# Will this change to a Trainium2 kernel pass its check?

The kernel runs 3 model parts in a row (tinystar, lstm, stablelm) on the 8 cores of one Trainium2 chip. It is written with Tile and Bass and kept as a source tree under src/, which a build step joins into one file. The check builds it, runs it in the instruction-level simulator with the race detector on, and compares the outputs with a reference. The source before the change passes.

## The change

~~~diff
--- a/src/common/order.py
+++ b/src/common/order.py
@@ -28,6 +28,7 @@
 class Section:
     def __init__(self, lanes, name):
         self.lanes, self.name, self.keys, self.credits, self.arrivals = lanes, name, {}, {}, {}
+        self.ends, self.hands = {}, []
         self.pe, self.act, self.dve, self.pool, self.sp = lanes.pe, lanes.act, lanes.dve, lanes.pool, lanes.sp
     def _all(self):
         return [self.pe, self.act, self.dve, self.pool, self.sp, *self.lanes.dmas]
@@ -37,8 +38,10 @@
         self.guard = self.lanes.tc.tile_critical(name=self.name, done=self.keys)
         self.guard.__enter__()
         return self
-    def done(self, lane, *tensors, at=None):
-        self.keys.setdefault((lane.sem, lane.n if at is None else at), []).extend(t[:] for t in tensors)
+    def done(self, lane, *tensors):
+        self.ends.setdefault(lane, {}).update((t.name, t) for t in tensors)
+    def hand(self, lane, *tensors, skip=0):
+        self.hands.append((lane, lane.n + skip, tensors))
     def give(self, what, lane, n=None):
         self.credits.setdefault(what, []).append((lane, lane.n if n is None else n))
     def claim(self, lane, *what):
@@ -55,8 +58,10 @@
         return n
     def __exit__(self, *args):
         if args[0] is None:
+            for lane, n, tensors in self.hands:
+                self.keys.setdefault((lane.sem, min(n, lane.n)), []).extend(t[:] for t in tensors)
             for lane in self._all():
                 if lane.n:
-                    self.keys.setdefault((lane.sem, lane.n), [])
+                    self.keys.setdefault((lane.sem, lane.n), []).extend(t[:] for t in self.ends.get(lane, {}).values())
         return self.guard.__exit__(*args)
 
--- a/src/common/stream.py
+++ b/src/common/stream.py
@@ -9,7 +9,7 @@
     def __init__(self, tensors):
         self.tensors, self.put, self.got = tensors, 0, 0
     def free(self, s, *tensors):
-        s.done(s.pe, *tensors)
+        s.hand(s.pe, *tensors)
         for t in tensors:
             s.give(t.name, s.pe)
     def load(self, view):
@@ -37,7 +37,7 @@
             s.claim(s.sp, *load.names)
             for out, in_ in load.copies:
                 s.load(lane, out, in_)
-            s.done(lane, load.tensor)
+            s.hand(lane, load.tensor)
             s.arrivals.setdefault(load.tensor.name, []).append((lane, lane.n))
             self.sent += 1
 
--- a/src/lstm/cell.py
+++ b/src/lstm/cell.py
@@ -23,7 +23,8 @@
                              skip_group_check=True)
         last = nc.tensor.matmul(out, lhsT=p.b_in[:, q * P:(q + 1) * P], rhs=c.ones[:, 0:len(steps) * SEQS], start=False, stop=False,
                                 skip_group_check=True)
-    s.done(s.pe, p.w_in, p.b_in, p.xs[i], c.ones, arena.pairs[i % 2], at=s.pe.mark(last))
+    s.pe.mark(last)
+    s.done(s.pe, p.w_in, p.b_in, p.xs[i], c.ones, arena.pairs[i % 2])
 def back(s, arena, p, i, t, state):
     nc, gates = s.lanes.nc, gates_of(arena, i)
     for q in (IN, FORGET, OUT, CELL):
@@ -33,8 +34,8 @@
                                     stop=k == KT - 1, skip_group_check=True)
             if q == IN and k == 0:
                 first = s.pe.mark(last)
-    s.done(s.pe, p.w_back, arena.pairs[i % 2], at=s.pe.mark(last))
-    return first, s.pe.n
+    s.done(s.pe, p.w_back, arena.pairs[i % 2])
+    return first, s.pe.mark(last)
 def advance(s, arena, p, i, t, ready):
     nc, gates = s.lanes.nc, gates_of(arena, i)
     view = gates.rearrange("p (q n) -> p q n", n=PITCH)[:, :, t * SEQS:(t + 1) * SEQS]
@@ -43,6 +44,7 @@
     sig = s.act.mark(nc.scalar.activation(p.gate[:, 0:3, :], view[:, 0:3, :], Act.Sigmoid))
     tan = s.act.mark(nc.scalar.activation(p.gate[:, CELL, :], view[:, CELL, :], Act.Tanh))
     s.give(("gates", i % 2), s.act, tan)
+    s.hand(s.act, arena.pairs[i % 2])
     s.dve.wait(s.act, sig)
     s.dve.mark(nc.vector.tensor_tensor(p.prod[:, 1, :], p.gate[:, FORGET, :], old[:], Alu.mult))
     s.dve.wait(s.act, tan)
@@ -52,8 +54,8 @@
     s.act.wait(s.dve, n)
     n = s.act.mark(nc.scalar.activation(p.prod[:, 0, :], new[:], Act.Tanh))
     s.dve.wait(s.act, n)
-    s.done(s.act, p.prod, new)
+    s.hand(s.act, p.gate, p.prod, new)
     s.dve.mark(nc.vector.tensor_tensor(p.send[t][:], p.gate[:, OUT, :], p.prod[:, 0, :], Alu.mult))
-    s.done(s.dve, p.gate, p.prod, p.send[t], *p.cell)
-    s.done(s.act, p.gate, arena.pairs[i % 2])
+    s.hand(s.dve, p.send[t])
+    s.hand(s.dve, p.gate, p.prod, *p.cell, skip=1)
 
--- a/src/lstm/plan.py
+++ b/src/lstm/plan.py
@@ -21,8 +21,9 @@
         self.w_own = const.take("ls_w_own", [P, KT, P], BF16)
         self.b_in = const.take("ls_b_in", [1, 4 * P], BF16)
         self.b_own = const.take("ls_b_own", [P, 1], F32)
-        self.w_in = arena.region("ring").take("ls_w_in", [P, KT, 4 * P], BF16)
-        self.w_back = arena.region("ring", skip=9 * 1024).take("ls_w_back", [P, KT, 4 * P], BF16)
+        raw = arena.region("raw")
+        self.w_in = raw.take("ls_w_in", [P, KT, 4 * P], BF16)
+        self.w_back = raw.take("ls_w_back", [P, KT, 4 * P], BF16)
         self.h0 = [arena.region("ring", skip=(8 + 9 * i) * 1024).take(f"ls_h0{i}", [SEQS, HID // 2], BF16) for i in range(2)]
         late = arena.region("ring", skip=62 * 1024)
         self.c0 = late.take("ls_c0", [SEQS, P], BF16)
--- a/src/lstm/project.py
+++ b/src/lstm/project.py
@@ -23,7 +23,8 @@
     s.give(bank, s.act, s.act.mark(nc.scalar.copy(p.y1[i][:].rearrange("p t u -> p (t u)"), ps)))
     s.done(s.pe, p.w_own, p.state[i], p.yt, c.ident, arena.pairs[bank // 2])
     s.done(s.dve, p.yt, p.b_own, p.xown, arena.pairs[bank // 2])
-    s.done(s.act, p.y1[i], arena.pairs[bank // 2])
+    s.hand(s.act, p.y1[i])
+    s.done(s.act, arena.pairs[bank // 2])
 def first_rows(s, arena, c, p, bank):
     nc = s.lanes.nc
     ps = arena.bank16(bank)[:, 0:P]
@@ -32,5 +33,5 @@
     s.dve.wait(s.pe, n)
     s.give(bank, s.dve, s.dve.mark(nc.vector.tensor_copy(p.first[:], ps)))
     s.done(s.pe, p.yt)
-    s.done(s.dve, p.first)
+    s.hand(s.dve, p.first)
 
--- a/src/schedule.py
+++ b/src/schedule.py
@@ -23,9 +23,9 @@
     w_q, w_k, w_v, w_o = stablelm_load.weights(ins, sl)
     slots = ts.slots.tensors
     w_back, w_in, h0a, h0b, c0, *rest = lstm_load.loads(ins, c, ls)
-    start = [w_v.over(slots[6]), w_in.over(slots[0]), w_back.over(slots[1]), h0a.over(slots[0]), h0b.over(slots[1]), c0.over(slots[6]), *rest]
+    start = [c0.over(slots[6]), *rest, w_v.over(slots[6]), h0a.over(slots[0]), w_q.over(slots[0]), h0b.over(slots[1]), w_k.over(slots[1])]
     wkv, w_q1, w_o1 = second[:3]
-    return [*first, *keys[0], *keys[1], wkv, w_q1, w_o1, *second[3:9], w_q, w_k, *keys[2], *keys[3], *second[9:], *keys[4], *start,
+    return [*first, *keys[0], *keys[1], wkv, w_q1, w_o1, *second[3:9], w_back, w_in, *keys[2], *keys[3], *second[9:], *keys[4], *start,
             *(half for pair in keys[5:] for half in pair), *values, w_o]
 def run(tc, ins, outs):
     nc = tc.nc
--- a/src/stablelm/attend.py
+++ b/src/stablelm/attend.py
@@ -120,5 +120,6 @@
         s.dve.wait(s.pe, n)
         s.dve.mark(nc.vector.tensor_copy(p.mixt[half][:].rearrange("p u b -> p (u b)"), out))
         s.done(s.pe, p.m1, p.stack, p.mixb, self.c.ident, *self.arena.pairs[0:2])
-        s.done(s.dve, p.mix32, p.mixb, p.mixt[half], p.stat, p.qkv, *self.arena.pairs[0:2])
+        s.hand(s.dve, p.mixt[half])
+        s.done(s.dve, p.mix32, p.mixb, p.stat, p.qkv, *self.arena.pairs[0:2])
 
--- a/src/stablelm/plan.py
+++ b/src/stablelm/plan.py
@@ -1,7 +1,7 @@
 from src.common.types import BF16, F32, P
 from src.stablelm.config import BATCH, CHUNK, GROUPS, HALF, HEADS, KT, OWN, PER, ROT, RUN
 KB = 1024
-VALUES = (("ring", 18 * KB), ("ring", 27 * KB), ("ring", 36 * KB), ("ring", 45 * KB), ("raw", 0), ("raw", 8 * KB), ("ring", 54 * KB), ("ring", 0))
+VALUES = (("ring", 18 * KB), ("ring", 27 * KB), ("ring", 36 * KB), ("ring", 45 * KB), ("raw", 0), ("ring", 0), ("ring", 54 * KB), ("raw", 8 * KB))
 class Plan:
     def __init__(self, arena):
         const = arena.region("const", skip=14 * KB + 512)
@@ -13,9 +13,7 @@
         self.stack = const.take("sl_stack", [P, OWN // HEADS], BF16)
         self.place = const.take("sl_place", [P, PER], F32)
         self.quarter = const.take("sl_quarter", [P, GROUPS], F32)
-        raw = arena.region("raw")
-        self.w = [raw.take(f"sl_w{n}", [P, KT, OWN], BF16) for n in "qk"]
-        self.w.append(arena.region("ring", skip=54 * KB).take("sl_wv", [P, KT, OWN], BF16))
+        self.w = [arena.region("ring", skip=skip * KB).take(f"sl_w{n}", [P, KT, OWN], BF16) for n, skip in (("q", 0), ("k", 9), ("v", 54))]
         self.w_o = arena.region("ring", skip=9 * KB).take("sl_w_o", [P, KT, OWN], BF16)
         keys = arena.region("keys")
         self.keys = [keys.take(f"sl_k{i}", [P, CHUNK, RUN], BF16) for i in range(BATCH // CHUNK)]
--- a/src/tinystar/project.py
+++ b/src/tinystar/project.py
@@ -26,7 +26,8 @@
     n = chain(s, out, lambda k: p.wkv[l][:, k, :], p, tiles)
     s.dve.wait(s.pe, n)
     s.dve.mark(s.lanes.nc.vector.tensor_scalar(p.kv[:], out, p.vec[l][:, B_KV:B_KV + 1], None, Alu.add))
-    s.done(s.dve, p.kv, arena.pairs[0])
+    s.hand(s.dve, p.kv)
+    s.done(s.dve, arena.pairs[0])
     s.done(s.pe, p.wkv[l], arena.pairs[0])
 def queries(s, arena, p, l, w, tiles):
     nc = s.lanes.nc
~~~

## Review

The change rewrites how a Section reports finished tensors and moves the LSTM and StableLM weights. What does src/common/order.py hold in full, in particular mark, wait, done, give, claim and the exit code?

~~~text
$ cat -n src/common/order.py | sed -n '1,75p'
1	class Lane:
2	    def __init__(self, engine, sem):
3	        self.engine, self.sem, self.n, self.seen = engine, sem, 0, {}
4	    def mark(self, inst, by=1):
5	        inst.then_inc(self.sem, by)
6	        self.n += by
7	        return self.n
8	    def wait(self, other, n):
9	        if n > self.seen.get(other, 0):
10	            self.engine.wait_ge(other.sem, n)
11	            self.seen[other] = n
12	    def wait_self(self):
13	        self.wait(self, self.n)
14	class Lanes:
15	    def __init__(self, tc):
16	        nc = tc.nc
17	        self.tc, self.nc = tc, nc
18	        self.pe = Lane(nc.tensor, tc.alloc_semaphore("lane_pe"))
19	        self.act = Lane(nc.scalar, tc.alloc_semaphore("lane_act"))
20	        self.dve = Lane(nc.vector, tc.alloc_semaphore("lane_dve"))
21	        self.pool = Lane(nc.gpsimd, tc.alloc_semaphore("lane_pool"))
22	        self.sp = Lane(nc.sync, None)
23	        self.dmas = []
24	    def dma(self, name):
25	        lane = Lane(None, self.tc.alloc_semaphore(name))
26	        self.dmas.append(lane)
27	        return lane
28	class Section:
29	    def __init__(self, lanes, name):
30	        self.lanes, self.name, self.keys, self.credits, self.arrivals = lanes, name, {}, {}, {}
31	        self.pe, self.act, self.dve, self.pool, self.sp = lanes.pe, lanes.act, lanes.dve, lanes.pool, lanes.sp
32	    def _all(self):
33	        return [self.pe, self.act, self.dve, self.pool, self.sp, *self.lanes.dmas]
34	    def __enter__(self):
35	        for lane in self._all():
36	            lane.n, lane.seen = 0, {}
37	        self.guard = self.lanes.tc.tile_critical(name=self.name, done=self.keys)
38	        self.guard.__enter__()
39	        return self
40	    def done(self, lane, *tensors, at=None):
41	        self.keys.setdefault((lane.sem, lane.n if at is None else at), []).extend(t[:] for t in tensors)
42	    def give(self, what, lane, n=None):
43	        self.credits.setdefault(what, []).append((lane, lane.n if n is None else n))
44	    def claim(self, lane, *what):
45	        for one in what:
46	            for other, n in self.credits.pop(one, ()):
47	                lane.wait(other, n)
48	    def arrived(self, lane, tensor):
49	        for dma, n in self.arrivals.get(tensor.name, ()):
50	            lane.wait(dma, n)
51	    def load(self, lane, out, in_, *tensors, engine=None):
52	        n = lane.mark((engine or self.lanes.nc.sync).dma_start(out=out, in_=in_), 16)
53	        if tensors:
54	            self.done(lane, *tensors)
55	        return n
56	    def __exit__(self, *args):
57	        if args[0] is None:
58	            for lane in self._all():
59	                if lane.n:
60	                    self.keys.setdefault((lane.sem, lane.n), [])
61	        return self.guard.__exit__(*args)
~~~

The diff touches src/common/stream.py. How does that file queue loads, free slots, and decide which load waits for which credit?

~~~text
$ cat -n src/common/stream.py | sed -n '1,60p'
1	RING = 10
2	class Load:
3	    def __init__(self, tensor, *copies):
4	        self.tensor, self.copies, self.names = tensor, copies, [tensor.name]
5	    def over(self, *tensors):
6	        self.names += [t.name for t in tensors]
7	        return self
8	class Slots:
9	    def __init__(self, tensors):
10	        self.tensors, self.put, self.got = tensors, 0, 0
11	    def free(self, s, *tensors):
12	        s.done(s.pe, *tensors)
13	        for t in tensors:
14	            s.give(t.name, s.pe)
15	    def load(self, view):
16	        self.put += 1
17	        t = self.tensors[(self.put - 1) % len(self.tensors)]
18	        return Load(t, (t[:], view))
19	    def halves(self, low, high):
20	        load = self.load(low)
21	        half = load.tensor.shape[0] // 2
22	        return Load(load.tensor, (load.tensor[0:half], low), (load.tensor[half:], high))
23	    def take(self):
24	        self.got += 1
25	        return self.tensors[(self.got - 1) % len(self.tensors)]
26	class Stream:
27	    def __init__(self, lanes):
28	        self.lanes = lanes
29	        self.rings = [lanes.dma(f"ring{i}") for i in range(RING)]
30	        self.loads, self.sent = [], 0
31	    def add(self, loads):
32	        self.loads += loads
33	    def pump(self, s, n=1):
34	        for load in self.loads[self.sent:self.sent + n]:
35	            lane = self.rings[self.sent % RING]
36	            s.sp.wait(lane, lane.n)
37	            s.claim(s.sp, *load.names)
38	            for out, in_ in load.copies:
39	                s.load(lane, out, in_)
40	            s.done(lane, load.tensor)
41	            s.arrivals.setdefault(load.tensor.name, []).append((lane, lane.n))
42	            self.sent += 1
~~~

order.py shows credits popped by claim and turned into waits. The diff reorders loads in src/schedule.py. What is the full load order there and in which order do the layers run against it?

~~~text
$ cat -n src/schedule.py | sed -n '1,80p'
1	from src.common.arena import Arena
2	from src.common.consts import Consts
3	from src.common.exchange import Exchange
4	from src.common.order import Lanes, Section
5	from src.common.stream import Stream
6	from src.duet import Duet
7	from src.outputs import PARTS, Outputs
8	from src.lstm import load as lstm_load
9	from src.lstm.config import STEPS
10	from src.lstm.plan import Plan as LstmPlan
11	from src.stablelm import load as stablelm_load
12	from src.stablelm.keys import Keys
13	from src.stablelm.plan import Plan as StablelmPlan
14	from src.tinystar import layers as tinystar
15	from src.tinystar import load as tinystar_load
16	from src.tinystar.plan import Plan as TinystarPlan
17	SENDS = 2 + STEPS + STEPS + 1 + PARTS + STEPS // 2 + 2 + 1
18	def all_loads(ins, c, ts, ls, sl):
19	    first, second = tinystar_load.loads(ins, ts, 0), tinystar_load.loads(ins, ts, 1)
20	    halves = stablelm_load.cache(sl.keys, ins["stablelm_k_past"], 2)
21	    keys = [halves[i:i + 2] for i in range(0, len(halves), 2)]
22	    values = stablelm_load.cache(sl.values, ins["stablelm_v_past"], 2)
23	    w_q, w_k, w_v, w_o = stablelm_load.weights(ins, sl)
24	    slots = ts.slots.tensors
25	    w_back, w_in, h0a, h0b, c0, *rest = lstm_load.loads(ins, c, ls)
26	    start = [w_v.over(slots[6]), w_in.over(slots[0]), w_back.over(slots[1]), h0a.over(slots[0]), h0b.over(slots[1]), c0.over(slots[6]), *rest]
27	    wkv, w_q1, w_o1 = second[:3]
28	    return [*first, *keys[0], *keys[1], wkv, w_q1, w_o1, *second[3:9], w_q, w_k, *keys[2], *keys[3], *second[9:], *keys[4], *start,
29	            *(half for pair in keys[5:] for half in pair), *values, w_o]
30	def run(tc, ins, outs):
31	    nc = tc.nc
32	    arena, lanes = Arena(nc), Lanes(tc)
33	    ts, ls, sl = TinystarPlan(arena), LstmPlan(arena), StablelmPlan(arena)
34	    outputs = Outputs(nc, outs)
35	    c = Consts(lanes, arena)
36	    stream = Stream(lanes)
37	    stream.add(all_loads(ins, c, ts, ls, sl))
38	    keys = Keys(lanes, arena, c, sl)
39	    buffers = [*(t[:] for t in (*ts.kvall, *ls.xt, *ls.state, sl.x, *sl.mixall, sl.y2all)), *outputs.buffers()]
40	    vectors = lanes.dma("sl_vectors")
41	    with Exchange(tc, SENDS, buffers) as exchange:
42	        def between():
43	            with Section(lanes, "sl_small") as s:
44	                stablelm_load.small(s, ins, sl, vectors)
45	        def before_last():
46	            with Section(lanes, "sl_columns") as s:
47	                stablelm_load.columns(s, arena, c, sl, 4)
48	        tinystar.run(lanes, arena, c, ts, stream, exchange, ins, between, before_last, keys)
49	        Duet(lanes, arena, c, ls, sl, keys, stream, exchange).run(ts.x, outputs)
50	    nc.sync.dma_start(out=outs[2][:, :], in_=sl.y2all[:].rearrange("b r n -> b (r n)"))
~~~

schedule.py line 49 hands the run to Duet. In which order does src/duet.py enter sections, pump the stream, and interleave LSTM steps with StableLM work?

~~~text
$ cat -n src/duet.py | sed -n '1,80p'
1	from src.common import norm
2	from src.common.order import Section
3	from src.lstm import cell, project, start, steps
4	from src.stablelm import attend, heads, load, output
5	class Duet:
6	    def __init__(self, lanes, arena, c, ls, sl, keys, stream, exchange):
7	        self.lanes, self.arena, self.c, self.ls, self.sl, self.stream, self.exchange = lanes, arena, c, ls, sl, stream, exchange
8	        self.keys = keys
9	        self.own = [lanes.dma(f"own{i}") for i in range(5)]
10	    def turn(self, n):
11	        return lambda s: self.keys.turn(s, n)
12	    def pump(self, n):
13	        return lambda s: self.stream.pump(s, n)
14	    def drive(self, i, quarters, step=(0, 1)):
15	        return lambda s: cell.drive(s, self.arena, self.c, self.ls, i, quarters, step)
16	    def second_drive(self, s):
17	        s.pe.wait(s.dve, 2)
18	        self.drive(0, range(4), (1,))(s)
19	    def by_step(self, n):
20	        return lambda s: s.give(("inputs", n // 2), s.dve, cell.by_step(s, s.dve, self.ls, n // 2, n % 2))
21	    def own_inputs(self, i):
22	        def piece(s):
23	            s.sp.wait(s.dve, s.dve.n)
24	            project.own_columns(s, self.c, self.ls, i, self.own[i])
25	        return piece
26	    def project(self, i):
27	        return lambda s: project.pair(s, self.arena, self.c, self.ls, i, 7)
28	    def first_rows(self, s):
29	        project.first_rows(s, self.arena, self.c, self.ls, 6)
30	    def statistics(self, s):
31	        heads.statistics(s, self.sl)
32	        load.own_input(s, self.c, self.sl, self.own[4])
33	    def turned(self, s):
34	        heads.turned(s, self.arena, self.c, self.sl)
35	    def qkv(self, part):
36	        return lambda s: heads.project(s, self.arena, self.c, self.sl, part)
37	    def spread(self, s):
38	        n = heads.rotate(s, self.sl)
39	        heads.spread(s, self.arena, self.c, self.sl, n)
40	    def pieces(self):
41	        low, high = (0, 1), (2, 3)
42	        return (
43	            (self.pump(1), self.second_drive, self.own_inputs(0), self.by_step(2), self.by_step(3), self.drive(1, low), self.turn(1)),
44	            (self.pump(1), self.own_inputs(1), self.drive(1, high), self.turn(3)),
45	            (self.pump(1), self.project(0), self.first_rows, self.by_step(4), self.by_step(5), self.drive(2, low), self.turn(2)),
46	            (self.pump(1), self.own_inputs(2), self.drive(2, high), self.statistics, self.by_step(6), self.by_step(7), self.turn(3)),
47	            (self.pump(1), self.own_inputs(3), self.turned, self.drive(3, low), self.turn(2)),
48	            (self.pump(1), self.drive(3, high), self.qkv(0)),
49	            (self.pump(1), self.qkv(1), self.project(1), self.turn(1)),
50	            (self.pump(1), self.qkv(2), self.project(2)),
51	        )
52	    def sends(self):
53	        ls, sl, gather = self.ls, self.sl, self.exchange.gather
54	        inputs = lambda n: lambda: start.send_inputs(ls, self.exchange, n)
55	        tokens = lambda n: lambda: self.outputs.tokens(self.exchange, ls, n)
56	        rows = lambda i: lambda: self.outputs.rows(self.exchange, ls, i)
57	        return ((inputs(4), inputs(5)), (inputs(6), inputs(7)), (lambda: gather(sl.x[:], ls.first[:]),), (tokens(0), tokens(1)),
58	                (tokens(2), tokens(3), rows(0)), (tokens(4), tokens(5)), (tokens(6), tokens(7), rows(1)), (rows(2),))
59	    def run(self, x, outputs):
60	        self.outputs = outputs
61	        lanes, arena, c, ls, sl = self.lanes, self.arena, self.c, self.ls, self.sl
62	        start.turned(lanes, arena, c, ls, x, self.exchange)
63	        start.start_state(lanes, arena, c, ls)
64	        with Section(lanes, "wait") as s:
65	            self.keys.turn(s, 5)
66	        for n, (pieces, sends) in enumerate(zip(self.pieces(), self.sends())):
67	            steps.run(lanes, arena, c, ls, n, self.exchange, pieces, sends)
68	            if n == 3:
69	                norm.power(lanes, c, sl)
70	        with Section(lanes, "last_rows") as s:
71	            self.stream.pump(s, len(self.stream.loads) - self.stream.sent)
72	            self.keys.turn(s, 32 - self.keys.next)
73	            self.spread(s)
74	            self.project(3)(s)
75	        outputs.rows(self.exchange, ls, 3)
76	        outputs.store(0)
77	        with Section(lanes, "decode") as s:
78	            d = attend.Decode(s, arena, c, sl)
79	            d.prepare()
80	            for g in range(4):
~~~

duet.py lines 40 to 51 show one load pumped per step, drives of w_in through step 5 and qkv parts in steps 5 to 7. How does src/lstm/steps.py order the recurrent part and the pieces inside each section, and the sends after it?

~~~text
$ cat -n src/lstm/steps.py | sed -n '1,24p'
1	from src.common.order import Section
2	from src.lstm import cell
3	def run(lanes, arena, c, p, n, exchange, pieces, after):
4	    i, t = divmod(n, 2)
5	    with Section(lanes, f"step{n}") as s:
6	        if n == 0:
7	            state = p.h0t
8	            first, ready = cell.back(s, arena, p, 0, 0, state)
9	            for k in range(2):
10	                cell.by_step(s, s.dve, p, 0, k)
11	            s.pe.wait(s.dve, 1)
12	            cell.drive(s, arena, c, p, 0, range(4), (0,))
13	            first = ready = s.pe.n
14	        else:
15	            state = p.state[(n - 1) // 2]
16	            first, ready = cell.back(s, arena, p, i, t, state[:, (n - 1) % 2])
17	        s.done(s.pe, state)
18	        cell.advance(s, arena, p, i, t, ready)
19	        s.sp.wait(s.pe, first)
20	        for piece in pieces:
21	            piece(s)
22	    exchange.gather(p.state[i][:, t], p.send[t][:])
23	    for piece in after:
24	        piece()
~~~

cell.py is changed to mark ends and hands separately. What are the marks, waits and returned counts in src/lstm/cell.py before the change, and which count does back return?

~~~text
$ cat -n src/lstm/cell.py | sed -n '1,58p'
1	from src.common.types import P, Act, Alu
2	from src.lstm.config import CELL, FORGET, FT, IN, KT, OUT, PER, PITCH, SEQS
3	def gates_of(arena, i):
4	    return arena.bank(2 * (i % 2), 2)
5	def fold(s, p):
6	    both = p.w_in[:, 0:2, :]
7	    s.dve.mark(s.lanes.nc.vector.tensor_tensor(both, both, p.w_in[:, FT:KT, :], Alu.add))
8	    s.done(s.dve, p.w_in)
9	def by_step(s, lane, p, i, t):
10	    src = p.xt[2 * i + t]
11	    view = src[:].rearrange("p r (f b) -> p f b r", f=FT)
12	    do = {s.dve: s.lanes.nc.vector.tensor_copy, s.act: s.lanes.nc.scalar.copy, s.pool: s.lanes.nc.gpsimd.tensor_copy}[lane]
13	    n = lane.mark(do(p.xs[i][:, t].rearrange("p f (b r) -> p f b r", r=8), view))
14	    s.done(lane, p.xs[i], src)
15	    return n
16	def drive(s, arena, c, p, i, quarters, steps=(0, 1)):
17	    nc, gates = s.lanes.nc, gates_of(arena, i)
18	    s.claim(s.pe, ("inputs", i), ("gates", i % 2))
19	    for q in quarters:
20	        out = gates[:, q * PITCH + steps[0] * SEQS:q * PITCH + (steps[-1] + 1) * SEQS]
21	        for k in range(FT):
22	            nc.tensor.matmul(out, lhsT=p.w_in[:, k, q * P:(q + 1) * P], rhs=p.xs[i][:, steps[0]:steps[-1] + 1, k, :], start=i > 0 and q % 2 == 0 and k == 0, stop=False,
23	                             skip_group_check=True)
24	        last = nc.tensor.matmul(out, lhsT=p.b_in[:, q * P:(q + 1) * P], rhs=c.ones[:, 0:len(steps) * SEQS], start=False, stop=False,
25	                                skip_group_check=True)
26	    s.done(s.pe, p.w_in, p.b_in, p.xs[i], c.ones, arena.pairs[i % 2], at=s.pe.mark(last))
27	def back(s, arena, p, i, t, state):
28	    nc, gates = s.lanes.nc, gates_of(arena, i)
29	    for q in (IN, FORGET, OUT, CELL):
30	        at = q * PITCH + t * SEQS
31	        for k in range(KT):
32	            last = nc.tensor.matmul(gates[:, at:at + SEQS], lhsT=p.w_back[:, k, q * P:(q + 1) * P], rhs=state[:, k, :], start=i + t == 0 and q % 2 == 0 and k == 0,
33	                                    stop=k == KT - 1, skip_group_check=True)
34	            if q == IN and k == 0:
35	                first = s.pe.mark(last)
36	    s.done(s.pe, p.w_back, arena.pairs[i % 2], at=s.pe.mark(last))
37	    return first, s.pe.n
38	def advance(s, arena, p, i, t, ready):
39	    nc, gates = s.lanes.nc, gates_of(arena, i)
40	    view = gates.rearrange("p (q n) -> p q n", n=PITCH)[:, :, t * SEQS:(t + 1) * SEQS]
41	    old, new = p.cell[t], p.cell[1 - t]
42	    s.act.wait(s.pe, ready)
43	    sig = s.act.mark(nc.scalar.activation(p.gate[:, 0:3, :], view[:, 0:3, :], Act.Sigmoid))
44	    tan = s.act.mark(nc.scalar.activation(p.gate[:, CELL, :], view[:, CELL, :], Act.Tanh))
45	    s.give(("gates", i % 2), s.act, tan)
46	    s.dve.wait(s.act, sig)
47	    s.dve.mark(nc.vector.tensor_tensor(p.prod[:, 1, :], p.gate[:, FORGET, :], old[:], Alu.mult))
48	    s.dve.wait(s.act, tan)
49	    s.dve.mark(nc.vector.tensor_tensor(p.prod[:, 0, :], p.gate[:, IN, :], p.gate[:, CELL, :], Alu.mult))
50	    s.dve.wait_self()
51	    n = s.dve.mark(nc.vector.tensor_tensor(new[:], p.prod[:, 0, :], p.prod[:, 1, :], Alu.add))
52	    s.act.wait(s.dve, n)
53	    n = s.act.mark(nc.scalar.activation(p.prod[:, 0, :], new[:], Act.Tanh))
54	    s.dve.wait(s.act, n)
55	    s.done(s.act, p.prod, new)
56	    s.dve.mark(nc.vector.tensor_tensor(p.send[t][:], p.gate[:, OUT, :], p.prod[:, 0, :], Alu.mult))
57	    s.done(s.dve, p.gate, p.prod, p.send[t], *p.cell)
58	    s.done(s.act, p.gate, arena.pairs[i % 2])
~~~

Which lines of src/tinystar pass pump counts?

~~~text
$ grep -rnE 'loads|pump|between|before_last|keys\.turn' src/tinystar
src/tinystar/layers.py:3:def run(lanes, arena, c, p, stream, exchange, ins, between, before_last, keys):
src/tinystar/layers.py:14:            between()
src/tinystar/layers.py:16:            before_last()
src/tinystar/start.py:39:        stream.pump(s, 2)
src/tinystar/ffn.py:44:def run(lanes, arena, c, p, l, cached, stream, loads):
src/tinystar/ffn.py:50:        stream.pump(s, loads[0])
src/tinystar/ffn.py:64:        stream.pump(s, loads[1])
src/tinystar/attend.py:135:def run(lanes, arena, c, p, l, stream, loads):
src/tinystar/attend.py:140:        stream.pump(s, loads)
src/tinystar/load.py:42:    loads = [p.slots.load(view("tinystar_w_q")), p.slots.halves(w_o[0], w_o[1])]
src/tinystar/load.py:43:    return loads + [p.slots.load(up[:, :, b * D:(b + 1) * D]) for b in range(4)] + [p.slots.load(down[b]) for b in range(4)]
src/tinystar/load.py:44:def loads(ins, p, l):
~~~

schedule.py line 25 unpacks w_back, w_in, h0a, h0b, c0 and a rest. Which loads does src/lstm/load.py return, and in which order?

~~~text
$ cat -n src/lstm/load.py | sed -n '1,18p'
1	import concourse.bass as bass
2	from src.common.stream import Load
3	from src.common.types import P
4	from src.lstm.config import GATES, HID
5	def gate_columns(pid, w, src):
6	    view = src.rearrange("(k p) (g c u) -> p g c k u", p=P, g=4, c=8)
7	    return Load(w, *((w[:, :, q * P:(q + 1) * P], view[:, g, bass.ds(pid, 1), :, :].rearrange("p c k u -> p (c k) u")) for q, g in enumerate(GATES)))
8	def own(pid, view):
9	    return view[:, bass.ds(pid, 1)]
10	def loads(ins, c, p):
11	    bias = ins["lstm_b_in"].rearrange("(o g c u) -> o g c u", o=1, g=4, c=8)
12	    b_in = Load(p.b_in, *((p.b_in[:, q * P:(q + 1) * P], bias[:, g, bass.ds(c.pid, 1), :].rearrange("o c u -> o (c u)")) for q, g in enumerate(GATES)))
13	    c0 = own(c.pid, ins["lstm_c0"].rearrange("b (c u) -> b c u", c=8)).rearrange("b c u -> b (c u)")
14	    b_row = own(c.pid, ins["lstm_b_o"].rearrange("(o c n) -> o c n", o=1, c=8)).rearrange("o c n -> o (c n)")
15	    w_own = own(c.pid, ins["lstm_w_o"].rearrange("(k p) (c u) -> p c k u", p=P, c=8)).rearrange("p c k u -> p (c k) u")
16	    h0 = [Load(t, (t[:], ins["lstm_h0"][:, i * HID // 2:(i + 1) * HID // 2])) for i, t in enumerate(p.h0)]
17	    return [gate_columns(c.pid, p.w_back, ins["lstm_w_back"]), gate_columns(c.pid, p.w_in, ins["lstm_w_in"]), *h0, Load(p.c0, (p.c0[:], c0)),
18	            Load(p.b_row, (p.b_row[:], b_row)), b_in, Load(p.w_own, (p.w_own[:], w_own))]
~~~

The earlier grep showed pump calls at lines 50 and 64 of src/tinystar/ffn.py. In what order do the frees, credits and pumps fall inside the out and ffn sections?

~~~text
$ cat -n src/tinystar/ffn.py | sed -n '1,70p'
1	from src.common import norm
2	from src.common.order import Section
3	from src.common.types import P, Act, Alu
4	from src.tinystar.config import B_M, B_UP, D, EPS, FFN, G_M, HALF, KT
5	from src.tinystar.project import normed
6	UP_BANKS = (4, 5, 0, 1, 4, 5)
7	def residual(s, arena, c, p, l, lhs, weights, row, ready):
8	    nc, n = s.lanes.nc, 6 * len(weights)
9	    for h in range(2):
10	        cols, out = slice(h * HALF, (h + 1) * HALF), arena.bank(2 + h)[:, 0:HALF]
11	        for k in range(n):
12	            ready(k)
13	            s.arrived(s.pe, weights[k // 6])
14	            nc.tensor.matmul(out, lhsT=lhs[:, k, :], rhs=weights[k // 6][:, k % 6, cols], start=k == 0, stop=False)
15	        bias = p.rows[l][:, row + cols.start:row + cols.stop]
16	        m = s.pe.mark(nc.tensor.matmul(out, lhsT=c.ones[:, 0:P], rhs=bias, start=False, stop=True))
17	        s.dve.wait(s.pe, m)
18	        s.dve.mark(nc.vector.tensor_tensor(p.x[h][:], p.x[h][:], out, Alu.add))
19	        s.dve.wait_self()
20	        s.dve.mark(nc.vector.bn_stats(p.st[:, h, :], p.x[h][:]))
21	def up(s, arena, p, l, weights, tiles):
22	    nc, groups = s.lanes.nc, []
23	    for g, bank in enumerate(UP_BANKS):
24	        s.claim(s.pe, bank)
25	        if g >= 4:
26	            s.pe.wait(s.act, groups[g - 4])
27	        for i in range(4):
28	            t = 4 * g + i
29	            w = weights[t // 6][:, :, t % 6::6]
30	            for k in range(KT):
31	                s.pe.wait(*tiles[k])
32	                last = nc.tensor.matmul(arena.bank(bank)[:, i * P:(i + 1) * P], lhsT=w[:, k, :], rhs=p.ht[:, k, :], start=k == 0, stop=k == KT - 1)
33	            if i == 3 or t % 6 == 5:
34	                n = s.pe.mark(last)
35	            if t % 6 == 5:
36	                p.slots.free(s, weights[t // 6])
37	        s.act.wait(s.pe, n)
38	        for i in range(4):
39	            t = 4 * g + i
40	            n = s.act.mark(nc.scalar.activation(p.hid[:, t, :], arena.bank(bank)[:, i * P:(i + 1) * P], Act.Gelu_apprx_tanh,
41	                                                bias=p.vec[l][:, B_UP + t:B_UP + t + 1]))
42	        groups.append(n)
43	    return groups
44	def run(lanes, arena, c, p, l, cached, stream, loads):
45	    pairs = arena.pairs
46	    with Section(lanes, f"out{l}") as s:
47	        w_o = p.slots.take()
48	        residual(s, arena, c, p, l, p.mix, [w_o], 0, lambda k: None)
49	        p.slots.free(s, w_o)
50	        stream.pump(s, loads[0])
51	        norm.finish_stats(s, p, EPS)
52	        s.done(s.pe, p.mix, p.rows[l], c.ones, pairs[1])
53	        s.done(s.dve, pairs[1], *p.x)
54	    norm.power(lanes, c, p)
55	    with Section(lanes, f"ffn{l}") as s:
56	        if l:
57	            cached.turn(s, 3, (s.act,))
58	        tiles = normed(s, arena, c, p, l, G_M, B_M)
59	        s.done(s.dve, p.mv, p.xn)
60	        ups = [p.slots.take() for _ in range(4)]
61	        groups = up(s, arena, p, l, ups, tiles)
62	        s.done(s.pe, p.ht, p.xn, pairs[0], pairs[2], pairs[3])
63	        s.done(s.act, p.ht, p.hid, p.vec[l], pairs[0], pairs[2], pairs[3])
64	        stream.pump(s, loads[1])
65	        downs = [p.slots.take() for _ in range(4)]
66	        residual(s, arena, c, p, l, p.hid, downs, D, lambda k: s.pe.wait(s.act, groups[k // 4]))
67	        p.slots.free(s, *downs)
68	        s.done(s.pe, p.hid, p.rows[l], pairs[1], c.ident, c.ones)
69	        norm.finish_stats(s, p, EPS)
70	        s.done(s.dve, p.ht, p.vec[l], pairs[1], pairs[3], *p.x)
~~~

order.py line 37 passes the keys to tile_critical as done. Which lines under docs explain the done keys of a critical section?

~~~text
$ grep -rnE 'done=|`done`|done keys?|tile_critical.*done' docs
(library or docs, not printed)
~~~

ffn.py frees w_o (line 49) before the pump of line 50 and the up blocks (line 36) before the pump of line 64, and the down blocks (line 67) after it; the pump counts come from elsewhere. src/tinystar/load.py lines 42 and 43 show ten slot loads per layer. Which pump counts does src/tinystar/layers.py pass to each section?

~~~text
$ cat -n src/tinystar/layers.py | sed -n '1,17p'
1	from src.tinystar import attend, ffn, project, start
2	from src.tinystar.config import E, LAYERS
3	def run(lanes, arena, c, p, stream, exchange, ins, between, before_last, keys):
4	    gap, vectors = start.run(lanes, arena, c, p, stream, ins)
5	    for l in range(LAYERS):
6	        project.run(lanes, arena, c, p, l, keys)
7	        exchange.gather(p.kvall[l][:], p.kv[:])
8	        if l == 0:
9	            start.later(lanes, arena, c, p, ins, gap, vectors)
10	        attend.run(lanes, arena, c, p, l, stream, (7, 12)[l])
11	        if l == 0:
12	            start.second_vectors(lanes, arena, c, p)
13	            lanes.nc.gpsimd.memset(p.qt[E:E + 1, :, :], 0.0)
14	            between()
15	        else:
16	            before_last()
17	        ffn.run(lanes, arena, c, p, l, keys, stream, ((1, 8), (1, 12))[l])
~~~

02-tile.md was pointed to at lines 118 to 160; start.py line 39 and layers.py lines 10 to 17 give pumps 2, 7, 1, 8, 12, 1, 12. What do those lines of the page say of overlapping placed tensors?

~~~text
$ cat -n docs/trainium-docs/programming-models/02-tile.md | sed -n '118,165p'
(library or docs, not printed)
~~~

src/common/norm.py and src/stablelm/keys.py were not read. Does the check agree that the moved weights and the later done counts stay ordered?

## Verdict

1. The change puts w_in and w_back in raw, w_q and w_k in ring slots 0 and 1, swaps two value places, moves done to each lane's final count and adds hand.
2. Pumps 2+7+1+8+12+1+12=43 (start.py 39, layers.py 10 and 17) load indices 0 to 42 before the steps; w_back and w_in (24, 25) go in attend1, indices 31 to 42 in ffn1 after up. The claims by c0, h0a and h0b of slots 6, 0 and 1 precede w_v, w_q and w_k on SP.
3. Eight step pumps end at index 50, so v4 over w_in, v5 over w_q, v7 over w_back and w_o over w_k go in last_rows. Their readers sit in earlier sections; by 02-tile.md, Tile orders at the edges of a section with `done=` the accesses to tensors that alloc_sbuf_tensor_at put on shared bytes under different names. h0a at ring 8 KB and c0 at 62 KB lie outside the 8 KB tiles.
4. Early release weighs most. hand keeps the old counts, except ACT on the gate pair, now at tan, and the DVE hand with skip: cell.py 43 and 44 are the gate pair's ACT reads. The skip only delays.
5. Later done counts could block: step pieces need gathers of earlier steps, so no cycle was found. Unread norm.py and keys.py lines stay open, with low weight.
6. Likely passes.

Forecast: passes.

## The check

~~~text
tile_stack_tinystar_lstm_stablelm.py: 33 modules, 1512 lines
Relative error of output 0 in the simulator: 4.693e-03
Relative error of output 1 in the simulator: 4.977e-03
Relative error of output 2 in the simulator: 6.113e-03
1 passed
~~~

## What the pass rests on

The check passed, with relative errors of 4.693e-03, 4.977e-03 and 6.113e-03, which agrees with the forecast but does not show why. This patch drops the claims on slot 0 from h0a and w_q in src/schedule.py. Does the SP queue then overwrite Tinystar's third up block in ffn1 before its tensor engine reads end?

The change places w_q at ring 0 and keeps h0a at ring 8 KB, both inside Tinystar slot 0. Both are pumped in ffn1, where layer 1's third up block is read from that slot. By 02-tile.md, Tile does not make one instruction of a section's body wait for another of the same body, so the claim on slots[0], which makes SP wait for the tensor engine count given by free, guards those reads. Without it the slot claims that SP has made in ffn1 by then cover just slots 5 and 6, freed earlier, and the loads of h0a and w_q likely conflict with the matmul reads of ts_w0.

~~~diff
--- a/src/schedule.py
+++ b/src/schedule.py
@@ -23,7 +23,7 @@
     w_q, w_k, w_v, w_o = stablelm_load.weights(ins, sl)
     slots = ts.slots.tensors
     w_back, w_in, h0a, h0b, c0, *rest = lstm_load.loads(ins, c, ls)
-    start = [c0.over(slots[6]), *rest, w_v.over(slots[6]), h0a.over(slots[0]), w_q.over(slots[0]), h0b.over(slots[1]), w_k.over(slots[1])]
+    start = [c0.over(slots[6]), *rest, w_v.over(slots[6]), h0a, w_q, h0b.over(slots[1]), w_k.over(slots[1])]
     wkv, w_q1, w_o1 = second[:3]
     return [*first, *keys[0], *keys[1], wkv, w_q1, w_o1, *second[3:9], w_back, w_in, *keys[2], *keys[3], *second[9:], *keys[4], *start,
             *(half for pair in keys[5:] for half in pair), *values, w_o]
~~~

The kernel builds, then the simulator likely stops with a data race in section ffn1 between the h0a or w_q load on SP's queue and the tensor engine's matmul reads of ts_w0.

~~~text
tile_stack_tinystar_lstm_stablelm.py: 33 modules, 1512 lines
E   concourse.bass_interp.WorkerRaceCondition: Worker process crashed during simulation: 1 (exit code 1), 2 (exit code 1), 3 (exit code 1), 4 (exit code 1), 5 (exit code 1), 6 (exit code 1), 7 (exit code 1), 8 (exit code 1)
E   Worker 1 raised bass_rust.RaceCondition: Single-core race (core 0)
E   WRITE(timed_kernel/ls_h00_174) without proper synchronization with prior op READ(timed_kernel/ts_w0_131) which is PE instruction #849, but this WRITE is only synchronized with PE instructions through #843. The current op is SDMA packets on HWDGE queue of SP (qSPDynamicHW) engines 0,1,2,3,4,5,6,7,8,9,10,11,12,13,14,15 (#74 on engine 0).
E   Prior Instruction I-1923 :  PE Matmult out=[dt.float32@banks01_set+512:[[1024, 128], [1, 128]]] in=[dt.bfloat16@timed_kernel/ts_ht_101_set+640:[[768, 128], [1, 128]], dt.bfloat16@timed_kernel/ts_w0_131_set+3840:[[4608, 128], [6, 128]]] start_tensor_calc=False stop_tensor_calc=True tile_size=(128, 128) tile_position=(0, 0)  layer=timed_kernel
E   Current Instruction I-2020 :  SP DMACopy wait:S[ring9]>=48 out=[dt.bfloat16@timed_kernel/ls_h00_174_set:[[512, 96], [1, 512]]] in=[dt.bfloat16@lstm_h0_set:[[1024, 96], [1, 512]]] queue=qSPDynamicHW mode=Copy oob_is_err=True cce_op=AluOpType.bypass single_packet=False ant_dge_precooked=True  update:S[ring9]+=16 layer=timed_kernel
E   Prior READ AP: PhysicalAccessPattern(ap=[[4608, 128], [6, 128]], offset=3840, dtype=dt.bfloat16, dynamic_ap_info=None, memref='timed_kernel/ts_w0_131', memsetref='timed_kernel/ts_w0_131_set', shape_register=None, bass_ap=None)
E   Current WRITE AP: PhysicalAccessPattern(ap=[[512, 96], [1, 512]], offset=0, dtype=dt.bfloat16, dynamic_ap_info=None, memref='timed_kernel/ls_h00_174', memsetref='timed_kernel/ls_h00_174_set', shape_register=None, bass_ap=None)
E   Shadow view of prior READ:973
E   Shadow view of current WRITE:1113
E   Prior Instruction Traceback:
E     File "test_sim_stack_tinystar_lstm_stablelm.py", line 1161, in test_tile_stack_tinystar_lstm_stablelm
E       _rtest()
E     File "test_sim_stack_tinystar_lstm_stablelm.py", line 867, in test_tile_stack_tinystar_lstm_stablelm
E       _ret = tile_stack_tinystar_lstm_stablelm_kernel(tc, ins, outs)
E     File "src/main.py:9, in tile_stack_tinystar_lstm_stablelm_kernel
E       schedule__run(tc, ins, outs)
E     File "src/schedule.py:48, in schedule__run
E       tinystar_layers__run(lanes, arena, c, ts, stream, exchange, ins, between, before_last, keys)
E     File "src/tinystar/layers.py:17, in tinystar_layers__run
E       tinystar_ffn__run(lanes, arena, c, p, l, keys, stream, ((1, 8), (1, 12))[l])
E     File "src/tinystar/ffn.py:61, in tinystar_ffn__run
E       groups = tinystar_ffn__up(s, arena, p, l, ups, tiles)
E     File "src/tinystar/ffn.py:32, in tinystar_ffn__up
E       last = nc.tensor.matmul(arena.bank(bank)[:, i * common_types__P:(i + 1) * common_types__P], lhsT=w[:, k, :], rhs=p.ht[:, k, :], start=k == 0, stop=k == tinystar_config__KT - 1)
E   Current Instruction Traceback:
E     File "test_sim_stack_tinystar_lstm_stablelm.py", line 1161, in test_tile_stack_tinystar_lstm_stablelm
E       _rtest()
E     File "test_sim_stack_tinystar_lstm_stablelm.py", line 867, in test_tile_stack_tinystar_lstm_stablelm
E       _ret = tile_stack_tinystar_lstm_stablelm_kernel(tc, ins, outs)
E     File "src/main.py:9, in tile_stack_tinystar_lstm_stablelm_kernel
E       schedule__run(tc, ins, outs)
E     File "src/schedule.py:48, in schedule__run
E       tinystar_layers__run(lanes, arena, c, ts, stream, exchange, ins, between, before_last, keys)
E     File "src/tinystar/layers.py:17, in tinystar_layers__run
E       tinystar_ffn__run(lanes, arena, c, p, l, keys, stream, ((1, 8), (1, 12))[l])
E     File "src/tinystar/ffn.py:64, in tinystar_ffn__run
E       stream.pump(s, loads[1])
E     File "src/common/stream.py:39, in pump
E       s.load(lane, out, in_)
E     File "src/common/order.py:55, in load
E       n = lane.mark((engine or self.lanes.nc.sync).dma_start(out=out, in_=in_), 16)
E   caused by RuntimeError: in instruction I-2020: OpDebugInfo(OpDebugInfoData { op_name: None, tensorizer_id: None, filename: Some("tile_stack_tinystar_lstm_stablelm.py"), lineno: Some(104), bass_funcname: Some("common_order__Section.load"), kernel_name: Some("test_tile_stack_tinystar_lstm_stablelm:timed_kernel"), 
E   (The other workers' errors are in this exception's `raised`, and on stderr.)
1 failed
~~~

## Why

In `src/schedule.py`, `h0a.over(slots[0])` makes `Stream.pump` claim slot 0 before SP issues the load, so SP waits for the `lane_pe` count that `Slots.free` recorded for `ts_w0`. The load of `w_q` follows in the same list. With both slot 0 claims removed, the run stopped with a RaceCondition: the write of `ls_h00` on SP's queue was ordered after PE instructions only through #843, while the read of `ts_w0` was PE #849. That run does not isolate `w_q`'s own claim, nor the raw placements, the value swap or the `done` and `hand` counts; the passing run covers these only together.

In these runs, the loads into slot 0's bytes in `ffn1` held where the first of them claimed that slot; where none did, that first load raced.

Read before the verdict: src/common/order.py:1-75, src/common/stream.py:1-60, src/schedule.py:1-80, src/duet.py:1-80, src/lstm/steps.py:1-24, src/lstm/cell.py:1-58, src/lstm/load.py:1-18, src/tinystar/ffn.py:1-70, src/tinystar/layers.py:1-17, docs/trainium-docs/programming-models/02-tile.md:118-165.
